# Will this change to a Trainium2 kernel pass its check?

The kernel runs 3 model parts in a row (unet, mamba780, pythia1b) on the 8 cores of one Trainium2 chip. It is written with Tile and Bass and kept as a source tree under src/, which a build step joins into one file. The check builds it, runs it in the instruction-level simulator with the race detector on, and compares the outputs with a reference. The source before the change passes.

## The change

~~~diff
--- a/src/common/consts.py
+++ b/src/common/consts.py
@@ -30,6 +30,7 @@
     g.affine_select(out=by_group, in_=by_group, compare_op=OP.not_equal, fill=1.0, base=0, pattern=[[0, 4], [-1, 4], [0, 8]], channel_multiplier=1)
     g.memset(s.identf[:], 0.0)
     diagonal(nc, s.identf[:], 128, 1.0)
+    g.memset(s.ones[:], 1.0)
     g.memset(s.mhalf[:], -0.5)
     g.memset(s.epsc[:, 0:1], 0.0)
     g.memset(s.epsc[:, 1:2], 1e-6)
@@ -49,7 +50,6 @@
 def third(k):
     nc, s = k.nc, k.s
     g = nc.gpsimd
-    g.memset(s.ones[:], 1.0)
     g.memset(s.onesf[:], 1.0)
     g.memset(s.negmask[:], 0.0)
     g.affine_select(out=s.negmask[:], in_=s.negmask[:], compare_op=OP.is_ge, fill=NEG, base=0, pattern=[[1, 128]], channel_multiplier=-1)
--- a/src/common/exchange.py
+++ b/src/common/exchange.py
@@ -1,6 +1,6 @@
 from contextlib import contextmanager
 from src.common.types import GROUP
-LOCAL = 2
+LOCAL = 3
 @contextmanager
 def opened(k, outs, pieces):
     with k.tc.collective(replica_groups=GROUP, shared_outs=outs, sems=pieces + LOCAL) as cc:
--- a/src/common/stream.py
+++ b/src/common/stream.py
@@ -6,11 +6,17 @@
         for dst, src in parts:
             k.nc.sync.dma_start(out=dst, in_=src).then_inc(k.ring[slot], 16)
         done[(k.ring[slot], 16 * len(parts))] = [tensor[:]]
-def now(k, name, loads, queue=None):
-    done, q = {}, queue or k.nc.sync
+def now(k, name, loads):
+    done = {}
     with k.tc.tile_critical(name=name, done=done):
-        for slot, tensor, parts in loads:
+        issue(k, done, loads)
+def start(k, x, vectors, weights):
+    done = {}
+    with k.tc.tile_critical(name="first_loads", done=done):
+        issue(k, done, x)
+        for slot, tensor, parts in vectors:
             for dst, src in parts:
-                q.dma_start(out=dst, in_=src).then_inc(k.ring[slot], 16)
+                k.nc.scalar.dma_start(out=dst, in_=src).then_inc(k.ring[slot], 16)
             done[(k.ring[slot], 16 * len(parts))] = [tensor[:]]
+        issue(k, done, weights, [(k.ring[slot], 16 * len(parts))])
 
--- /dev/null
+++ b/src/common/warm.py
@@ -0,0 +1,5 @@
+def warm(k, n, bank):
+    for _ in range(n):
+        m = k.nc.tensor.matmul(k.bank(bank), lhsT=k.s.ident[:], rhs=k.s.ones[:, 0:1].broadcast_to([128, 512]), start=True, stop=True)
+    m.then_inc(k.pe, 1)
+
--- a/src/loads.py
+++ b/src/loads.py
@@ -10,9 +10,10 @@
 def by_chunk(w, src):
     return [(w[:], src.rearrange("(c p) n -> p c n", p=128))]
 def start(k):
+    return [(0, k.s.xt, [(k.s.xt[:], k.i["unet_x"][:, :].rearrange("(a p) c -> p a c", p=128))])]
+def first(k):
     s, i = k.s, k.i
-    return [(0, s.xt, [(s.xt[:], i["unet_x"][:, :].rearrange("(a p) c -> p a c", p=128))]),
-            (1, s.wc1, taps(s.wc1, i["unet_w_c1"])),
+    return [(1, s.wc1, taps(s.wc1, i["unet_w_c1"])),
             (2, s.kn, [(s.kn[:], i["pythia1b_k_past"][:, 0].rearrange("b s e -> s b e"))])]
 def conv0(k):
     s, i = k.s, k.i
@@ -26,21 +27,18 @@
             (6, s.wo0, [(s.wo0[:], by_head[0])]), (7, s.wo1, [(s.wo1[:], by_head[1])])]
 def qkv(k):
     s, i = k.s, k.i
-    return [(8, s.wdt, repeated(s.wdt, i["mamba780_w_dt"][:, :])), (9, s.wu, repeated(s.wu, k.own(i["mamba780_w_u"][:, :], 384)))]
+    return [(8, s.wdt, repeated(s.wdt, i["mamba780_w_dt"][:, :])), (9, s.wu, repeated(s.wu, k.own(i["mamba780_w_u"][:, :], 384))),
+            (10, s.wbc, repeated(s.wbc, i["mamba780_w_u"][:, 3072:3328]))]
 def scores(k):
     s, i = k.s, k.i
-    return [(10, s.wbc, repeated(s.wbc, i["mamba780_w_u"][:, 3072:3328])), (11, s.wz, repeated(s.wz, i["mamba780_w_z"][:, :]))]
-def proj(k):
-    s, i = k.s, k.i
-    return [(0, s.wmo, by_chunk(s.wmo, i["mamba780_w_o"][:, :]))]
+    return [(11, s.wz, repeated(s.wz, i["mamba780_w_z"][:, :])), (3, s.pk, by_chunk(s.pk, i["pythia1b_w_k"][:, :])),
+            (4, s.pv, by_chunk(s.pv, i["pythia1b_w_v"][:, :])), (0, s.wmo, by_chunk(s.wmo, i["mamba780_w_o"][:, :]))]
 def project(k):
     s, i = k.s, k.i
-    return [(1, s.pup, by_chunk(s.pup, i["pythia1b_w_up"][:, :])), (3, s.pk, by_chunk(s.pk, i["pythia1b_w_k"][:, :]))]
+    return [(1, s.pup, by_chunk(s.pup, i["pythia1b_w_up"][:, :])), (2, s.po, by_chunk(s.po, i["pythia1b_w_o"][:, :]))]
 def tail(k):
     s, i = k.s, k.i
-    return [(4, s.pv, by_chunk(s.pv, i["pythia1b_w_v"][:, :])), (5, s.val, [(s.val[:], i["pythia1b_v_past"][:, 0].rearrange("b s e -> s b e"))])]
+    return [(5, s.val, [(s.val[:], i["pythia1b_v_past"][:, 0].rearrange("b s e -> s b e"))])]
 def down(k, first, last):
     return [(6 + n, k.s.pdown, [(k.s.pdown[:, 2 * n : 2 * n + 2, :], k.i["pythia1b_w_down"][256 * n : 256 * n + 256, :].rearrange("(c p) n -> p c n", p=128))]) for n in range(first, last)]
-def norm(k):
-    return [*down(k, 1, 4), (0, k.s.po, by_chunk(k.s.po, k.i["pythia1b_w_o"][:, :]))]
 
--- a/src/mamba/intake.py
+++ b/src/mamba/intake.py
@@ -2,27 +2,37 @@
 from src.common.types import FN, OP
 from src.mamba.config import CHUNKS, CUT, D, EPS, ORDER, OUT, T, UH
 def chunk(s, c):
-    return getattr(s, f"xf{c % 5}")[:, c // 5, :] if c < 10 else s.xe[:, c - 10, :]
+    return getattr(s, f"xf{c % 5}")[:, c // 5, :]
+def prepare(k):
+    g, s = k.nc.gpsimd, k.s
+    g.memset(s.sel5[:], 0.0)
+    g.affine_select(out=s.sel5[:], in_=s.sel5[:], compare_op=OP.not_equal, fill=1.0, base=0, pattern=[[-1, 5], [1, 128]], channel_multiplier=-5)
+    g.memset(s.u[:, :, UH - 3 : UH], 0.0)
+    g.memset(s.ones96[:], 1.0)
 def local_moves(k):
     nc, s = k.nc, k.s
-    nc.gpsimd.memset(s.u[:, :, UH - 3 : UH], 0.0)
-    nc.gpsimd.memset(s.ones96[:], 1.0)
-    for c in ORDER[0:10]:
-        n = 26 if c < 6 else 25
-        nc.sync.dma_start(out=s.xe[c // 2 : 5 * (n - 1) + c // 2 + 1 : 5, c % 2, :], in_=chunk(s, c)[0:n])
     nc.sync.dma_start(out=k.y0d[:, 1280:1536], in_=k.y0d[:, 0:256])
     mine = bass.ds(k.pid * OUT, OUT)
     nc.sync.dma_start(out=s.xres24[:], in_=k.y0d[CUT:T, mine])
     nc.sync.dma_start(out=s.xres[:], in_=k.y0d[0:T, mine].rearrange("(a p) c -> p a c", p=128))
     nc.sync.dma_start(out=k.o[0][:, :], in_=k.y0d[:, 0:1280])
+def repeat(k):
+    for n in range(2):
+        for a in range(5):
+            m = k.nc.tensor.matmul(k.bank(n, 128, T), lhsT=k.s.sel5[:, a, :], rhs=chunk(k.s, 2 * a + n)[0:26], start=a == 0, stop=a == 4)
+        m.then_inc(k.pe, 1)
 def gains(k):
     for i, c in enumerate(ORDER):
-        k.nc.vector.tensor_scalar(k.s.xg[:, c, :], chunk(k.s, c), k.s.gamf[:, c : c + 1], None, OP.mult).then_inc(k.dve, 1)
+        if c >= 10:
+            k.nc.vector.wait_ge(k.pe, i)
+        k.nc.vector.tensor_scalar(k.s.xg[:, c, :], chunk(k.s, c) if c < 10 else k.bank(c - 10, 128, T), k.s.gamf[:, c : c + 1], None, OP.mult).then_inc(k.dve, 1)
 def squares(k):
     for i, c in enumerate(ORDER):
         if i >= 4:
             k.nc.scalar.wait_ge(k.pe, i - 3)
-        k.nc.scalar.activation(k.s.sq[:, i % 4, :], chunk(k.s, c), FN.Square).then_inc(k.act, 1)
+        if c >= 10:
+            k.nc.scalar.wait_ge(k.dve, i + 1)
+        k.nc.scalar.activation(k.s.sq[:, i % 4, :], chunk(k.s, c) if c < 10 else k.bank(c - 10, 128, T), FN.Square).then_inc(k.act, 1)
 def summed(k, i):
     k.nc.tensor.wait_ge(k.act, i + 1)
     for tt in range(3):
--- a/src/mamba/plan.py
+++ b/src/mamba/plan.py
@@ -9,7 +9,7 @@
     *[(f"xf{n}", "late", 2560 + 1536 * n, (128, 2, 384), BF) for n in range(5)],
     *[(f"mgall{n}", "late", 6144 * (n % 2), (128, 8, 384), BF) for n in range(3)],
     ("xg", "act", 0, (128, 12, 384), BF),
-    ("xe", "act", 9216, (128, 2, 384), BF),
+    ("sel5", "w_unet", 15616, (26, 5, 128), BF),
     ("act5", "act", 10752, (128, 5, 384), BF),
     ("gate", "act", 14592, (128, 3, 384), BF),
     ("rbc", "act", 16896, (128, 384), F32),
--- a/src/mamba/project.py
+++ b/src/mamba/project.py
@@ -4,9 +4,9 @@
 from src.mamba.config import CHUNKS, CUT, ORDER, T, TAIL, UH
 BANK = (4, 5, 0, 1, 4)
 CONV = (2, 7, 6, 2, 7)
-READY = (11, 12, 16, 18, 21)
+READY = (13, 14, 18, 20, 23)
 SCALED = (15, 16, 17, 18, 26)
-DONE = (19, 20, 22, 23, 25)
+DONE = (21, 22, 24, 25, 27)
 CONV_FREE = (0, 0, 0, 15, 16)
 def taps(k):
     for t in range(5):
@@ -28,6 +28,8 @@
             m = t.matmul(k.bank(CONV[n], 128, T), lhsT=s.dtap[:, n, j, :], rhs=s.u[:, n, UH - 3 + j : UH - 3 + j + T], start=j == 0, stop=j == 3)
         m.then_inc(k.pe, 1)
     for i, c in enumerate(ORDER):
+        if i == 10:
+            intake.repeat(k)
         t.wait_ge(k.dve, i + 1)
         last = [tile(0, c, i), tile(1, c, i), t.matmul(k.bank(6, 96, T), lhsT=s.wdt96[:, c, :], rhs=s.xg[:, c, :], start=i == 0, stop=i == CHUNKS - 1)]
         if i == CHUNKS - 1:
@@ -36,6 +38,7 @@
         if i:
             intake.summed(k, i - 1)
     intake.summed(k, CHUNKS - 1)
+    t.wait_ge(k.act, 12)
     whole(2)
     intake.spread(k)
     whole(3)
@@ -55,14 +58,14 @@
         v.wait_ge(k.pe, READY[n])
         v.tensor_mul(s.u[:, n, UH : UH + T], k.bank(BANK[n], 128, T), s.rbc[:]).then_inc(k.dve, 1)
     intake.gains(k)
-    intake.root(k, pe=15, dve=12)
+    intake.root(k, pe=17, dve=12)
     v.wait_ge(k.act, 13)
     v.tensor_mul(s.rem[:], k.bank(6, 96, T), s.rbc[0:96]).then_inc(k.dve, 1)
     for n in range(4):
         scaled(n)
     steps.running_sum(k, act=14, dve=18)
     scaled(4)
-    v.wait_ge(k.pe, 24)
+    v.wait_ge(k.pe, 26)
     v.tensor_tensor(s.gate24[:], k.bank(5, 128, 3 * TAIL).rearrange("p (n t) -> p n t", n=3), s.rbc[:, CUT:T].unsqueeze(1).broadcast_to([128, 3, TAIL]), OP.mult).then_inc(k.dve, 1)
 def scalar_engine(k):
     s, a = k.s, k.nc.scalar
@@ -70,7 +73,7 @@
         a.wait_ge(k.pe, DONE[n])
         a.activation(s.act5[:, n, :], k.bank(CONV[n], 128, T), FN.Silu).then_inc(k.act, 1)
     intake.squares(k)
-    a.wait_ge(k.pe, 17)
+    a.wait_ge(k.pe, 19)
     a.copy(s.rbc[:], k.bank(3, 128, T)).then_inc(k.act, 1)
     steps.positive(k, dve=14)
     for n in range(4):
@@ -80,10 +83,10 @@
     silu(4)
 def project(k, loads):
     s = k.s
-    x = [getattr(s, f"xf{n}")[:] for n in range(5)] + [s.xe[:]]
-    done = {(k.pe, 25): [s.wu[:], s.wbc[:], s.wz[:], s.wdt96[:], s.dtap[:], s.ones[:], s.identf[:], s.u[:], s.sq[:], s.rt[:], s.xg[:], *k.whole(*range(8))],
-            (k.act, 20): [*x, s.act5[:], s.gate24[:], s.dtv[:], s.sq[:], s.rbc[:], s.dtc[:], *k.whole(2, 6, 7)],
-            (k.dve, 27): [*x, s.xg[:], s.gamf[:], s.u[:], s.rem[:], s.run[:], s.parts[:], s.hi[:], s.rt[:], s.rbc[:], s.gate24[:], s.ones96[:], s.dtc[:], *k.whole(0, 4, 5, 6, 7)],
+    x = [getattr(s, f"xf{n}")[:] for n in range(5)] + [s.sel5[:]]
+    done = {(k.pe, 27): [*x, s.wu[:], s.wbc[:], s.wz[:], s.wdt96[:], s.dtap[:], s.ones[:], s.identf[:], s.u[:], s.sq[:], s.rt[:], s.xg[:], *k.whole(*range(8))],
+            (k.act, 20): [*x[:5], s.act5[:], s.gate24[:], s.dtv[:], s.sq[:], s.rbc[:], s.dtc[:], *k.whole(0, 2, 6, 7)],
+            (k.dve, 27): [*x[:5], s.xg[:], s.gamf[:], s.u[:], s.rem[:], s.run[:], s.parts[:], s.hi[:], s.rt[:], s.rbc[:], s.gate24[:], s.ones96[:], s.dtc[:], *k.whole(0, 4, 5, 6, 7)],
             (k.pool, 1): [s.rt[:], s.mhalf[:]]}
     with k.tc.tile_critical(name="mamba_project", done=done):
         stream.issue(k, done, loads, [(k.dve, 10)])
--- a/src/schedule.py
+++ b/src/schedule.py
@@ -9,8 +9,7 @@
         mamba(k)
         pythia(k)
 def unet(k):
-    stream.now(k, "first_loads", loads.start(k))
-    stream.now(k, "unet_vectors", vectors.residues(k), k.nc.scalar)
+    stream.start(k, loads.start(k), vectors.residues(k), loads.first(k))
     consts.first(k)
     consts.second(k)
     k.read_index()
@@ -30,8 +29,9 @@
     u_at.attend(k, loads.scores(k))
     steps.prepare(k)
     vectors.turn_pythia(k)
+    m_in.prepare(k)
     cache.turn_keys(k, 8, 12, (4, 5))
-    proj.output(k, loads.proj(k))
+    proj.output(k)
 def mamba(k):
     m_in.local_moves(k)
     m_pr.project(k, loads.project(k))
@@ -43,7 +43,7 @@
     ssd.gate(k, 2)
     ssd.grams(k)
 def pythia(k):
-    p_in.norm(k, loads.norm(k))
+    p_in.norm(k, loads.down(k, 1, 4))
     for a in range(2):
         ssd.pair(k, a)
         m_out.send(k, a)
--- a/src/unet/conv.py
+++ b/src/unet/conv.py
@@ -2,6 +2,7 @@
 from src.common.groupnorm import constants, scale_and_bias
 from src.common.types import FN, OP
 from src.common.vectors import UNET
+from src.common.warm import warm
 from src.unet.config import BIAS, SCALE, T, TAPS
 from src.unet.intake import pieces, silu
 ORDER = (1, 0, 2)
@@ -40,8 +41,8 @@
     h, out = pieces(k, src), pieces(k, dst)
     with exchange.opened(k, [p[:] for p in out], 5) as cc:
         used = [*constants(s), *k.whole(0, 2, 7)]
-        done = {(k.pe, 9): [w[:], *(p[:] for p in h), s.qsel[:], s.vrow_u[:], s.rsel[:], s.pb[:], *([s.ident[:], s.x0a[:], s.x0q[:], s.x0b[:]] if which else [])],
-                (k.pool, 1): used}
+        done = {(k.pe, 9): [w[:], *(p[:] for p in h), s.qsel[:], s.vrow_u[:], s.rsel[:], s.pb[:], *([s.x0a[:], s.x0q[:], s.x0b[:]] if which else [])],
+                (k.pe, 10): [s.ident[:], s.ones[:], *k.whole(6)], (k.pool, 1): used}
         if which:
             done |= {(k.dve, 12): [s.hla[:], *used], (k.act, 4): [s.hlb[:], s.x1a[:], s.x1b[:], s.pb[:], *used]}
         else:
@@ -52,6 +53,7 @@
             a.wait_ge(k.pe, 5)
             a.copy(s.pb[:], k.bank(2)).then_inc(k.act, 1)
             scale_and_bias(k, (1, k.bank(1, 128, 128), 6), (0, k.bank(0), 8), vg, vb, pe=8, dve=0, pool=0)
+            warm(k, 14, 6)
             if which:
                 a.wait_ge(k.pe, 7)
                 a.copy(s.x1b[:], k.bank(3, 32)).then_inc(k.act, 1)
--- a/src/unet/intake.py
+++ b/src/unet/intake.py
@@ -2,6 +2,7 @@
 from src.common.groupnorm import constants, scale_and_bias
 from src.common.types import FN
 from src.common.vectors import UNET, turn_residues
+from src.common.warm import warm
 from src.unet.config import BIAS, SCALE, T
 def pieces(k, which):
     return [getattr(k.s, f"h{which}{n}") for n in range(5)]
@@ -17,7 +18,7 @@
     out = pieces(k, "a")
     with exchange.opened(k, [p[:] for p in out], 5) as cc:
         used = [*constants(s), *k.whole(0, 2, 7)]
-        done = {(k.pe, 5): [s.xt[:], s.ident[:], s.vrow_u[:]], (k.act, 3): [s.x0a[:], s.x0b[:], s.x0q[:]], (k.act, 4): [s.hla[:]], (k.act, 5): [s.hlb[:], *used], (k.dve, 12): [*used, *k.whole(6)], (k.pool, 1): used}
+        done = {(k.pe, 5): [s.xt[:], s.vrow_u[:]], (k.pe, 6): [s.ident[:], s.ones[:], *k.whole(5)], (k.act, 3): [s.x0a[:], s.x0b[:], s.x0q[:]], (k.act, 4): [s.hla[:]], (k.act, 5): [s.hlb[:], *used], (k.dve, 12): [*used, *k.whole(6)], (k.pool, 1): used}
         with k.tc.tile_critical(name="unet_intake", done=done):
             for g in range(4):
                 m = t.matmul(k.bank(1, 128, 128)[32 * g : 32 * g + 32], lhsT=s.xt[:, g, 4:160:5], rhs=s.ident[:], start=True, stop=True)
@@ -34,6 +35,7 @@
                 nc.scalar.wait_ge(sem, count)
                 nc.scalar.copy(dst[:], src).then_inc(k.act, 1)
             scale_and_bias(k, (1, k.bank(1, 128, 128), 1), (0, k.bank(0), 2), UNET.index("g_r1"), UNET.index("b_r1"), pe=4, dve=0, pool=0, vectors=4)
+            warm(k, 18, 5)
             silu(k, (11, 12))
         exchange.gather(k, cc, exchange.channels(out, s.hla, s.hlb, T))
 
--- a/src/unet/plan.py
+++ b/src/unet/plan.py
@@ -31,9 +31,9 @@
     ("negm", "act", 39040, (128, 12), BF),
     ("rec", "act", 39072, (128, 12), F32),
     ("vaug", "act", 39168, (128, 4, 3, 66), BF),
-    ("y0a", "act", 33408, (128, 512), BF),
-    ("y0b", "act", 34432, (32, 512), BF),
-    ("y0tok", "act", 35456, (128, 4, 160), BF),
+    ("y0b", "w_unet", 12288, (32, 512), BF),
+    ("y0tok", "w_unet", 13312, (128, 4, 160), BF),
+    ("y0a", "w_unet", 14592, (128, 512), BF),
     ("pt0", "late", 2560, (128, 4, 512), BF),
     ("pt1", "late", 6656, (128, 4, 512), BF),
     ("mixtok0", "w_unet", 0, (128, 4, 64), BF),
--- a/src/unet/proj.py
+++ b/src/unet/proj.py
@@ -1,8 +1,8 @@
-from src.common import exchange, stream
+from src.common import exchange
 from src.common.types import OP
 from src.common.vectors import UNET
 from src.unet.config import T
-def output(k, loads):
+def output(k):
     nc, s = k.nc, k.s
     t, v, a = nc.tensor, nc.vector, nc.scalar
     steps = [(s.wos[:, i, :], s.mixs_all[:].rearrange("p r f -> p (r f)")[:, i * T : i * T + T]) for i in range(4)]
@@ -13,7 +13,6 @@
         done = {(k.pe, 2): [s.wos[:], s.wo0[:], s.wo1[:], s.mixs_all[:], s.mix0_all[:], s.mix1_all[:]], (k.pe, 5): [s.qsel[:], s.pb[:], s.ident[:]],
                 (k.dve, 1): [s.y0a[:]], (k.dve, 2): [s.y0b[:], s.x1a[:], s.x1b[:], s.uvec[:], *k.whole(0, 2)], (k.act, 3): [s.y0tok[:], s.pb[:], *k.whole(2, 4, 5)]}
         with k.tc.tile_critical(name="unet_proj", done=done):
-            stream.issue(k, done, loads, [(k.pe, 1)])
             for lo, hi in ((0, 4), (4, 12), (12, 20)):
                 for n in range(lo, hi):
                     m = t.matmul(k.bank(2)[32 * (n % 4) : 32 * (n % 4) + 32], lhsT=steps[n][0][:, 4:160:5], rhs=steps[n][1], start=n < 4, stop=n >= 16)
~~~

## Review

The change moves tiles, merges loads and adds warm matmuls. In src/unet/plan.py y0a, y0b and y0tok are moved. Which tiles stand at which w_unet, act and late offsets in this plan?

~~~text
$ cat -n src/unet/plan.py | sed -n '1,45p'
1	from src.common.types import BF, F32
2	TENSORS = [
3	    ("wc1", "w_unet", 0, (128, 3, 10, 160), BF),
4	    ("wc2", "w_unet", 9600, (128, 3, 10, 160), BF),
5	    ("wqkv", "w_unet", 19200, (128, 10, 576), BF),
6	    ("wo0", "w_unet", 30720, (64, 8, 160), BF),
7	    ("wo1", "late", 0, (64, 8, 160), BF),
8	    ("wos", "w_unet", 33280, (64, 4, 160), BF),
9	    *[(f"ha{n}", "act", 2048 * n, (128, 2, 512), BF) for n in range(5)],
10	    *[(f"hb{n}", "act", 10240 + 2048 * n, (128, 2, 512), BF) for n in range(5)],
11	    ("mix0_all", "w_unet", 4096, (64, 8, 512), BF),
12	    ("mix1_all", "act", 10240, (64, 8, 512), BF),
13	    ("mixs_all", "act", 18432, (64, 8, 256), BF),
14	    ("x1a", "act", 22528, (128, 512), F32),
15	    ("x1b", "act", 24576, (32, 512), F32),
16	    ("x0a", "act", 26624, (128, 512), BF),
17	    ("x0b", "act", 27648, (32, 512), BF),
18	    ("x0q", "act", 28672, (128, 128), BF),
19	    ("hla", "act", 28928, (128, 512), BF),
20	    ("hlb", "act", 29952, (32, 512), BF),
21	    ("pb", "act", 30976, (128, 512), BF),
22	    ("qtmp", "act", 30976, (64, 256), F32),
23	    ("nrm", "act", 32000, (128, 32), F32),
24	    ("xt", "act", 32128, (128, 4, 160), BF),
25	    ("q0", "act", 33408, (65, 512), BF),
26	    ("q1", "act", 34432, (65, 512), BF),
27	    ("qs", "act", 35456, (65, 256), BF),
28	    ("k0", "act", 35968, (65, 512), BF),
29	    ("k1", "act", 36992, (65, 512), BF),
30	    ("ks", "act", 38016, (65, 512), BF),
31	    ("negm", "act", 39040, (128, 12), BF),
32	    ("rec", "act", 39072, (128, 12), F32),
33	    ("vaug", "act", 39168, (128, 4, 3, 66), BF),
34	    ("y0a", "act", 33408, (128, 512), BF),
35	    ("y0b", "act", 34432, (32, 512), BF),
36	    ("y0tok", "act", 35456, (128, 4, 160), BF),
37	    ("pt0", "late", 2560, (128, 4, 512), BF),
38	    ("pt1", "late", 6656, (128, 4, 512), BF),
39	    ("mixtok0", "w_unet", 0, (128, 4, 64), BF),
40	    ("mixtok1", "w_unet", 512, (128, 4, 64), BF),
41	    ("mixtoks", "w_unet", 1024, (128, 2, 64), BF),
42	    ("mix0", "w_unet", 1280, (64, 512), BF),
43	    ("mix1", "w_unet", 2304, (64, 512), BF),
44	    ("mixs", "w_unet", 3328, (64, 256), BF),
45	]
~~~

In src/mamba/plan.py xe leaves act and sel5 enters w_unet at 15616. Which tiles of this plan stand at which offsets?

~~~text
$ cat -n src/mamba/plan.py | sed -n '1,52p'
1	from src.common.types import BF, F32
2	TENSORS = [
3	    ("wz", "w_mamba", 0, (128, 12, 384), BF),
4	    ("wmo", "w_mamba", 9216, (128, 24, 192), BF),
5	    ("wu", "w_mamba", 18432, (128, 12, 384), BF),
6	    ("wbc", "w_mamba", 27648, (128, 12, 256), BF),
7	    ("wdt", "w_mamba", 33792, (128, 12, 6), BF),
8	    ("wdt96", "w_mamba", 33952, (128, 12, 96), BF),
9	    *[(f"xf{n}", "late", 2560 + 1536 * n, (128, 2, 384), BF) for n in range(5)],
10	    *[(f"mgall{n}", "late", 6144 * (n % 2), (128, 8, 384), BF) for n in range(3)],
11	    ("xg", "act", 0, (128, 12, 384), BF),
12	    ("xe", "act", 9216, (128, 2, 384), BF),
13	    ("act5", "act", 10752, (128, 5, 384), BF),
14	    ("gate", "act", 14592, (128, 3, 384), BF),
15	    ("rbc", "act", 16896, (128, 384), F32),
16	    ("parts", "act", 18432, (96, 384), BF),
17	    ("vdt", "act", 19200, (128, 3, 384), BF),
18	    ("gt", "act", 21504, (128, 768), BF),
19	    ("mloc", "act", 23040, (128, 3, 384), BF),
20	    ("xres", "act", 25344, (128, 3, 192), BF),
21	    ("y1", "act", 26496, (128, 3, 192), BF),
22	    ("u", "act", 27648, (128, 5, 400), BF),
23	    ("sq", "act", 31648, (128, 4, 384), BF),
24	    ("dtv", "act", 34720, (96, 384), F32),
25	    ("run", "act", 36256, (96, 384), F32),
26	    ("rem", "act", 37792, (96, 384), F32),
27	    ("hi", "act", 39328, (96, 384), BF),
28	    ("rt", "act", 40096, (128, 8), F32),
29	    ("dtt", "act", 40128, (128, 3, 6), F32),
30	    ("pexp", "act", 40224, (96, 6, 24), BF),
31	    ("gate24", "act", 40512, (128, 3, 24), F32),
32	    ("xres24", "late", 10240, (24, 192), BF),
33	    ("ones96", "late", 10624, (96, 384), F32),
34	    ("g24", "act", 27648, (128, 3, 24), BF),
35	    ("ex24", "act", 27808, (128, 3, 6, 24), BF),
36	    ("m24", "act", 28672, (128, 3, 6, 24), BF),
37	    ("w24", "act", 29536, (128, 3, 24), F32),
38	    ("q24", "act", 29824, (128, 3, 24), BF),
39	    ("mg24", "act", 29984, (128, 3, 24), BF),
40	    ("ss24", "act", 30144, (1, 24), F32),
41	    ("mg24all", "act", 30240, (128, 8, 72), BF),
42	    ("ss24all", "act", 31392, (8, 24), F32),
43	    ("y1t", "act", 31488, (24, 192), BF),
44	    ("r24", "act", 31872, (24, 2), F32),
45	    ("dx", "act", 27648, (128, 2, 768), BF),
46	    ("mm", "act", 30720, (128, 2, 768), BF),
47	    ("wtmp", "act", 33792, (128, 384), F32),
48	    ("msq", "act", 35328, (128, 384), BF),
49	    ("ssrow", "act", 36096, (128, 3), F32),
50	    ("ssall", "act", 36128, (128, 8, 3), F32),
51	    ("r2", "act", 36224, (128, 6), F32),
52	]
~~~

The changed plans place y0b, y0tok and y0a at w_unet 12288, 13312 and 14592, and sel5 at 15616 up to 16896, inside wc2 (9600 to 19200). In which order do the stages run that use them?

~~~text
$ cat -n src/schedule.py | sed -n '1,59p'
1	from src import loads
2	from src.common import consts, stream, vectors
3	from src.mamba import intake as m_in, output as m_out, project as m_pr, ssd, steps, tail as m_tail
4	from src.pythia import cache, heads, intake as p_in, output as p_out
5	from src.unet import attention as u_at, conv, intake as u_in, proj, qkv as u_qkv
6	def run(k):
7	    with k.tc.manual_schedule():
8	        unet(k)
9	        mamba(k)
10	        pythia(k)
11	def unet(k):
12	    stream.now(k, "first_loads", loads.start(k))
13	    stream.now(k, "unet_vectors", vectors.residues(k), k.nc.scalar)
14	    consts.first(k)
15	    consts.second(k)
16	    k.read_index()
17	    stream.now(k, "unet_biases", vectors.heads(k))
18	    u_in.intake(k)
19	    conv.first(k, loads.conv0(k))
20	    stream.now(k, "mamba_vectors", vectors.mamba(k))
21	    consts.third(k)
22	    vectors.turn_heads(k)
23	    cache.turn_keys(k, 0, 4, (4, 5))
24	    conv.second(k, loads.conv1(k))
25	    stream.now(k, "pythia_vectors", vectors.pythia(k))
26	    vectors.turn_mamba(k)
27	    m_pr.taps(k)
28	    cache.turn_keys(k, 4, 8, (4, 5))
29	    u_qkv.project(k, loads.qkv(k))
30	    u_at.attend(k, loads.scores(k))
31	    steps.prepare(k)
32	    vectors.turn_pythia(k)
33	    cache.turn_keys(k, 8, 12, (4, 5))
34	    proj.output(k, loads.proj(k))
35	def mamba(k):
36	    m_in.local_moves(k)
37	    m_pr.project(k, loads.project(k))
38	    m_tail.tail(k, loads.tail(k))
39	    ssd.gate(k, 0)
40	    m_out.tail(k, loads.down(k, 0, 1))
41	    p_in.receive(k)
42	    ssd.gate(k, 1)
43	    ssd.gate(k, 2)
44	    ssd.grams(k)
45	def pythia(k):
46	    p_in.norm(k, loads.norm(k))
47	    for a in range(2):
48	        ssd.pair(k, a)
49	        m_out.send(k, a)
50	    m_out.part(k, 0)
51	    ssd.pair(k, 2)
52	    m_out.send(k, 2)
53	    heads.heads(k)
54	    p_in.residual(k)
55	    p_out.down(k)
56	    m_out.part(k, 1)
57	    m_out.part(k, 2)
58	    p_out.finish(k)
59	    m_out.finish(k)
~~~

The hazards are tiles sharing bytes, warm matmul banks, shifted counts in project, and LOCAL going from 2 to 3 in src/common/exchange.py. How are the semaphores of a collective used in that file, and which indices depend on LOCAL?

~~~text
$ cat -n src/common/exchange.py | sed -n '1,25p'
1	from contextlib import contextmanager
2	from src.common.types import GROUP
3	LOCAL = 2
4	@contextmanager
5	def opened(k, outs, pieces):
6	    with k.tc.collective(replica_groups=GROUP, shared_outs=outs, sems=pieces + LOCAL) as cc:
7	        yield cc
8	def exchange(k, cc, moves, form):
9	    left, incs = k.nc.gpsimd.remote_dma_broadcast_local_sem_inc, []
10	    for n, (out, in_, pattern, sizes) in enumerate(moves):
11	        mine = cc.sems[n % LOCAL - LOCAL]
12	        if n >= LOCAL:
13	            cc.wait_inc(mine, left, acquire_for_writing=[moves[n - LOCAL][1]], block_collective=True)
14	        incs.append(cc.remote_dma_broadcast_einops(out, in_, remote_sem=cc.sems[n], sizes=sizes, local_sem=mine, **{form: pattern}))
15	    for n in range(max(0, len(moves) - LOCAL), len(moves)):
16	        cc.wait_inc(cc.sems[n % LOCAL - LOCAL], left, acquire_for_writing=[moves[n][1]], block_collective=True)
17	    for n, inc in enumerate(incs):
18	        cc.wait_inc(cc.sems[n], inc, acquire=[moves[n][0]])
19	def gather(k, cc, moves):
20	    exchange(k, cc, moves, "repeat")
21	def scatter(k, cc, moves):
22	    exchange(k, cc, moves, "rearrange")
23	def channels(pieces, a, b, cols):
24	    rows = [a[32 * r : 32 * r + 32, 0:cols] for r in range(4)] + [b[:, 0:cols]]
25	    return [(pieces[r][:, :, 0:cols], rows[r], "R (p c) f -> S (R p) c f", dict(c=2, p=16)) for r in range(5)]
~~~

The changed project.py shifts PE counts by two and waits for Activation at 12. What is the order of PE, Vector and Activation instructions in the unchanged project.py?

~~~text
$ cat -n src/mamba/project.py | sed -n '1,80p'
1	from src.common import stream
2	from src.common.types import FN, OP
3	from src.mamba import intake, steps
4	from src.mamba.config import CHUNKS, CUT, ORDER, T, TAIL, UH
5	BANK = (4, 5, 0, 1, 4)
6	CONV = (2, 7, 6, 2, 7)
7	READY = (11, 12, 16, 18, 21)
8	SCALED = (15, 16, 17, 18, 26)
9	DONE = (19, 20, 22, 23, 25)
10	CONV_FREE = (0, 0, 0, 15, 16)
11	def taps(k):
12	    for t in range(5):
13	        for j in range(4):
14	            k.nc.gpsimd.tensor_scalar(k.s.dtap[:, t, j, :], k.s.ident[:], k.s.vm[:, 4 * t + j : 4 * t + j + 1], None, OP.mult)
15	def tensor_engine(k):
16	    s, t = k.s, k.nc.tensor
17	    def tile(n, c, i):
18	        w, at = (s.wu, 128 * n) if n < 3 else (s.wbc, 128 * (n - 3))
19	        return t.matmul(k.bank(BANK[n], 128, T), lhsT=w[:, c, at : at + 128], rhs=s.xg[:, c, :], start=i == 0, stop=i == CHUNKS - 1)
20	    def whole(n):
21	        for i, c in enumerate(ORDER):
22	            m = tile(n, c, i)
23	        m.then_inc(k.pe, 1)
24	    def conv(n):
25	        t.wait_ge(k.dve, SCALED[n])
26	        t.wait_ge(k.act, CONV_FREE[n])
27	        for j in range(4):
28	            m = t.matmul(k.bank(CONV[n], 128, T), lhsT=s.dtap[:, n, j, :], rhs=s.u[:, n, UH - 3 + j : UH - 3 + j + T], start=j == 0, stop=j == 3)
29	        m.then_inc(k.pe, 1)
30	    for i, c in enumerate(ORDER):
31	        t.wait_ge(k.dve, i + 1)
32	        last = [tile(0, c, i), tile(1, c, i), t.matmul(k.bank(6, 96, T), lhsT=s.wdt96[:, c, :], rhs=s.xg[:, c, :], start=i == 0, stop=i == CHUNKS - 1)]
33	        if i == CHUNKS - 1:
34	            for m in last:
35	                m.then_inc(k.pe, 1)
36	        if i:
37	            intake.summed(k, i - 1)
38	    intake.summed(k, CHUNKS - 1)
39	    whole(2)
40	    intake.spread(k)
41	    whole(3)
42	    conv(0), conv(1)
43	    t.wait_ge(k.dve, SCALED[0])
44	    whole(4)
45	    conv(2), conv(3)
46	    t.wait_ge(k.dve, SCALED[1])
47	    for n in range(3):
48	        for i, c in enumerate(ORDER):
49	            m = t.matmul(k.bank(5, 128, TAIL, TAIL * n), lhsT=s.wz[:, c, 128 * n : 128 * n + 128], rhs=s.xg[:, c, CUT:T], start=i == 0, stop=i == CHUNKS - 1)
50	    m.then_inc(k.pe, 1)
51	    conv(4)
52	def vector_engine(k):
53	    s, v = k.s, k.nc.vector
54	    def scaled(n):
55	        v.wait_ge(k.pe, READY[n])
56	        v.tensor_mul(s.u[:, n, UH : UH + T], k.bank(BANK[n], 128, T), s.rbc[:]).then_inc(k.dve, 1)
57	    intake.gains(k)
58	    intake.root(k, pe=15, dve=12)
59	    v.wait_ge(k.act, 13)
60	    v.tensor_mul(s.rem[:], k.bank(6, 96, T), s.rbc[0:96]).then_inc(k.dve, 1)
61	    for n in range(4):
62	        scaled(n)
63	    steps.running_sum(k, act=14, dve=18)
64	    scaled(4)
65	    v.wait_ge(k.pe, 24)
66	    v.tensor_tensor(s.gate24[:], k.bank(5, 128, 3 * TAIL).rearrange("p (n t) -> p n t", n=3), s.rbc[:, CUT:T].unsqueeze(1).broadcast_to([128, 3, TAIL]), OP.mult).then_inc(k.dve, 1)
67	def scalar_engine(k):
68	    s, a = k.s, k.nc.scalar
69	    def silu(n):
70	        a.wait_ge(k.pe, DONE[n])
71	        a.activation(s.act5[:, n, :], k.bank(CONV[n], 128, T), FN.Silu).then_inc(k.act, 1)
72	    intake.squares(k)
73	    a.wait_ge(k.pe, 17)
74	    a.copy(s.rbc[:], k.bank(3, 128, T)).then_inc(k.act, 1)
75	    steps.positive(k, dve=14)
76	    for n in range(4):
77	        silu(n)
78	    a.wait_ge(k.dve, 27)
79	    a.activation(s.gate24[:], s.gate24[:], FN.Silu).then_inc(k.act, 1)
80	    silu(4)
~~~

The project section calls functions in src/mamba/intake.py whose counts matter. Which increments and waits do gains, squares, summed, spread and root make there?

~~~text
$ cat -n src/mamba/intake.py | sed -n '1,41p'
1	import concourse.bass as bass
2	from src.common.types import FN, OP
3	from src.mamba.config import CHUNKS, CUT, D, EPS, ORDER, OUT, T, UH
4	def chunk(s, c):
5	    return getattr(s, f"xf{c % 5}")[:, c // 5, :] if c < 10 else s.xe[:, c - 10, :]
6	def local_moves(k):
7	    nc, s = k.nc, k.s
8	    nc.gpsimd.memset(s.u[:, :, UH - 3 : UH], 0.0)
9	    nc.gpsimd.memset(s.ones96[:], 1.0)
10	    for c in ORDER[0:10]:
11	        n = 26 if c < 6 else 25
12	        nc.sync.dma_start(out=s.xe[c // 2 : 5 * (n - 1) + c // 2 + 1 : 5, c % 2, :], in_=chunk(s, c)[0:n])
13	    nc.sync.dma_start(out=k.y0d[:, 1280:1536], in_=k.y0d[:, 0:256])
14	    mine = bass.ds(k.pid * OUT, OUT)
15	    nc.sync.dma_start(out=s.xres24[:], in_=k.y0d[CUT:T, mine])
16	    nc.sync.dma_start(out=s.xres[:], in_=k.y0d[0:T, mine].rearrange("(a p) c -> p a c", p=128))
17	    nc.sync.dma_start(out=k.o[0][:, :], in_=k.y0d[:, 0:1280])
18	def gains(k):
19	    for i, c in enumerate(ORDER):
20	        k.nc.vector.tensor_scalar(k.s.xg[:, c, :], chunk(k.s, c), k.s.gamf[:, c : c + 1], None, OP.mult).then_inc(k.dve, 1)
21	def squares(k):
22	    for i, c in enumerate(ORDER):
23	        if i >= 4:
24	            k.nc.scalar.wait_ge(k.pe, i - 3)
25	        k.nc.scalar.activation(k.s.sq[:, i % 4, :], chunk(k.s, c), FN.Square).then_inc(k.act, 1)
26	def summed(k, i):
27	    k.nc.tensor.wait_ge(k.act, i + 1)
28	    for tt in range(3):
29	        m = k.nc.tensor.matmul(k.bank(7, 128, 1, tt), lhsT=k.s.sq[:, i % 4, 128 * tt : 128 * tt + 128], rhs=k.s.ones[:, 0:1], start=i == 0 and tt == 0, stop=i == CHUNKS - 1,
30	                               skip_group_check=True)
31	    m.then_inc(k.pe, 1)
32	def root(k, pe, dve):
33	    k.nc.vector.wait_ge(k.pe, pe)
34	    k.nc.vector.tensor_scalar(k.s.rt[:, 0:3], k.bank(7, 128, 3), 1.0 / D, EPS, OP.mult, OP.add).then_inc(k.dve, 1)
35	    k.nc.gpsimd.wait_ge(k.dve, dve + 1)
36	    k.nc.gpsimd.tensor_tensor(k.s.rt[:, 4:7], k.s.rt[:, 0:3], k.s.mhalf[:].broadcast_to([128, 3]), OP.pow).then_inc(k.pool, 1)
37	def spread(k):
38	    k.nc.tensor.wait_ge(k.pool, 1)
39	    for tt in range(3):
40	        m = k.nc.tensor.matmul(k.bank(3, 128, 128, 128 * tt), lhsT=k.s.rt[:, 4 + tt : 5 + tt].broadcast_to([128, 128]), rhs=k.s.identf[:], start=True, stop=True)
41	    m.then_inc(k.pe, 1)
~~~

Those lines showed the order: proj.output, then local_moves and project, with 15 old PE counts before whole(2). What are ORDER, CHUNKS, CUT and T?

~~~text
$ cat -n src/mamba/config.py | sed -n '1,11p'
1	T = 384
2	D = 1536
3	CHUNKS = 12
4	ORDER = (0, 5, 1, 6, 2, 7, 3, 8, 4, 9, 10, 11)
5	HEADS = 6
6	OUT = 192
7	TAIL = 24
8	CUT = T - TAIL
9	UH = 16
10	EPS = 1e-5
11	PAIRS = ((0, 0, 384), (2, 384, 128), (1, 512, 256))
~~~

ORDER ends in 10, 11, and PE counts 10 and 11 are the two repeats. The changed conv and intake add warm matmuls on bank 6 and bank 5 counted on k.pe. What else increments k.pe, and what uses those banks, in src/unet/conv.py?

~~~text
$ cat -n src/unet/conv.py | sed -n '1,71p'
1	from src.common import exchange, stream
2	from src.common.groupnorm import constants, scale_and_bias
3	from src.common.types import FN, OP
4	from src.common.vectors import UNET
5	from src.unet.config import BIAS, SCALE, T, TAPS
6	from src.unet.intake import pieces, silu
7	ORDER = (1, 0, 2)
8	def step(k, w, piece, r, n, tile):
9	    c, j = n // TAPS, ORDER[n % TAPS]
10	    lo, hi = max(0, 1 - j), T - max(0, j - 1)
11	    for q in range(4) if tile == 0 else ((6 * r + n) % 4,):
12	        m = k.nc.tensor.matmul(k.bank(2 * tile)[32 * q : 32 * q + 32, lo:hi], lhsT=w[:, j, 5 * c + r, 4 if tile else q : 160 : 5],
13	                               rhs=piece[:, c, lo + j - 1 : hi + j - 1], start=False, stop=6 * r + n >= (26 if tile else 29))
14	    return m
15	def tensor_engine(k, which, w, h):
16	    s, t = k.s, k.nc.tensor
17	    for q in range(4):
18	        t.matmul(k.bank(0)[32 * q : 32 * q + 32], lhsT=s.vrow_u[:, q:160:5], rhs=s.rsel[:, which : which + 1].broadcast_to([10, T]), start=True, stop=False)
19	        t.matmul(k.bank(2)[32 * q : 32 * q + 32], lhsT=s.vrow_u[:, 4:160:5], rhs=s.rsel[:, (2 if q else which) : (3 if q else which + 1)].broadcast_to([10, T]), start=True, stop=False)
20	    if which:
21	        t.matmul(k.bank(0), lhsT=s.ident[:], rhs=s.x0a[:], start=False, stop=False)
22	        t.matmul(k.bank(1, 128, 128), lhsT=s.ident[:], rhs=s.x0q[:], start=True, stop=False)
23	        t.matmul(k.bank(3, 32), lhsT=s.ident[0:32, 0:32], rhs=s.x0b[:], start=True, stop=False)
24	    for r, piece in enumerate(h):
25	        for n in range(6):
26	            m = step(k, w, piece, r, n, 1)
27	        m.then_inc(k.pe, 1)
28	        for n in range(6):
29	            if r == 4 and n == 4:
30	                t.wait_ge(k.act, 1)
31	                for g in range(4):
32	                    m = t.matmul(k.bank(1, 128, 128)[32 * g : 32 * g + 32], lhsT=s.qsel[:], rhs=s.pb[:, 128 * g : 128 * g + 128], start=not which, stop=True)
33	                m.then_inc(k.pe, 1)
34	                t.matmul(k.bank(3, 32), lhsT=s.qsel[:], rhs=s.pb[:], start=not which, stop=True).then_inc(k.pe, 1)
35	            m = step(k, w, piece, r, n, 0)
36	    m.then_inc(k.pe, 1)
37	def conv(k, which, w, src, dst, vg, vb, loads):
38	    nc, s, n = k.nc, k.s, k.s.nrm
39	    a = nc.scalar
40	    h, out = pieces(k, src), pieces(k, dst)
41	    with exchange.opened(k, [p[:] for p in out], 5) as cc:
42	        used = [*constants(s), *k.whole(0, 2, 7)]
43	        done = {(k.pe, 9): [w[:], *(p[:] for p in h), s.qsel[:], s.vrow_u[:], s.rsel[:], s.pb[:], *([s.ident[:], s.x0a[:], s.x0q[:], s.x0b[:]] if which else [])],
44	                (k.pool, 1): used}
45	        if which:
46	            done |= {(k.dve, 12): [s.hla[:], *used], (k.act, 4): [s.hlb[:], s.x1a[:], s.x1b[:], s.pb[:], *used]}
47	        else:
48	            done |= {(k.dve, 11): used, (k.act, 2): [s.hla[:]], (k.act, 3): [s.hlb[:], s.pb[:], *used]}
49	        with k.tc.tile_critical(name=f"unet_conv{which}", done=done):
50	            stream.issue(k, done, loads, [(k.pe, 4)])
51	            tensor_engine(k, which, w, h)
52	            a.wait_ge(k.pe, 5)
53	            a.copy(s.pb[:], k.bank(2)).then_inc(k.act, 1)
54	            scale_and_bias(k, (1, k.bank(1, 128, 128), 6), (0, k.bank(0), 8), vg, vb, pe=8, dve=0, pool=0)
55	            if which:
56	                a.wait_ge(k.pe, 7)
57	                a.copy(s.x1b[:], k.bank(3, 32)).then_inc(k.act, 1)
58	                a.wait_ge(k.dve, 4)
59	                a.copy(s.x1a[:], k.bank(0)).then_inc(k.act, 1)
60	                a.wait_ge(k.dve, 11)
61	                a.activation(s.hlb[:], k.bank(3, 32), FN.Identity, bias=n[0:32, BIAS + 1 : BIAS + 2], scale=n[0:32, SCALE + 1 : SCALE + 2]).then_inc(k.act, 1)
62	                nc.vector.wait_ge(k.act, 3)
63	                nc.vector.wait_ge(k.dve, 11)
64	                nc.vector.tensor_scalar(s.hla[:], k.bank(0), n[:, SCALE : SCALE + 1], n[:, BIAS : BIAS + 1], OP.mult, OP.add).then_inc(k.dve, 1)
65	            else:
66	                silu(k, (10, 11))
67	        exchange.gather(k, cc, exchange.channels(out, s.hla, s.hlb, T))
68	def first(k, loads):
69	    conv(k, 0, k.s.wc1, "a", "b", UNET.index("g_r2"), UNET.index("b_r2"), loads)
70	def second(k, loads):
71	    conv(k, 1, k.s.wc2, "b", "a", UNET.index("g_at"), UNET.index("b_at"), loads)
~~~

For the U-Net intake with warm(k, 18, 5): which PE counts, waits and banks does src/unet/intake.py use before the change?

~~~text
$ cat -n src/unet/intake.py | sed -n '1,38p'
1	from src.common import exchange
2	from src.common.groupnorm import constants, scale_and_bias
3	from src.common.types import FN
4	from src.common.vectors import UNET, turn_residues
5	from src.unet.config import BIAS, SCALE, T
6	def pieces(k, which):
7	    return [getattr(k.s, f"h{which}{n}") for n in range(5)]
8	def silu(k, dve):
9	    s, n = k.s, k.s.nrm
10	    for tile, (dst, src) in enumerate(((s.hla, k.bank(0)), (s.hlb, k.bank(3, 32)))):
11	        rows = slice(0, src.shape[0])
12	        k.nc.scalar.wait_ge(k.dve, dve[tile])
13	        k.nc.scalar.activation(dst[:], src, FN.Silu, bias=n[rows, BIAS + tile : BIAS + tile + 1], scale=n[rows, SCALE + tile : SCALE + tile + 1]).then_inc(k.act, 1)
14	def intake(k):
15	    nc, s = k.nc, k.s
16	    t = nc.tensor
17	    out = pieces(k, "a")
18	    with exchange.opened(k, [p[:] for p in out], 5) as cc:
19	        used = [*constants(s), *k.whole(0, 2, 7)]
20	        done = {(k.pe, 5): [s.xt[:], s.ident[:], s.vrow_u[:]], (k.act, 3): [s.x0a[:], s.x0b[:], s.x0q[:]], (k.act, 4): [s.hla[:]], (k.act, 5): [s.hlb[:], *used], (k.dve, 12): [*used, *k.whole(6)], (k.pool, 1): used}
21	        with k.tc.tile_critical(name="unet_intake", done=done):
22	            for g in range(4):
23	                m = t.matmul(k.bank(1, 128, 128)[32 * g : 32 * g + 32], lhsT=s.xt[:, g, 4:160:5], rhs=s.ident[:], start=True, stop=True)
24	            m.then_inc(k.pe, 1)
25	            for g in range(4):
26	                for r in range(4):
27	                    m = t.matmul(k.bank(0, 128, 128, 128 * g)[32 * r : 32 * r + 32], lhsT=s.xt[:, g, r:160:5], rhs=s.ident[:], start=True, stop=True)
28	            m.then_inc(k.pe, 1)
29	            for g in range(4):
30	                m = t.matmul(k.bank(3, 32, 128, 128 * g), lhsT=s.xt[:, g, 4:160:5], rhs=s.ident[:], start=True, stop=True)
31	            m.then_inc(k.pe, 1)
32	            turn_residues(k).then_inc(k.pe, 1)
33	            for dst, src, sem, count in ((s.x0q, k.bank(1, 128, 128), k.dve, 1), (s.x0a, k.bank(0), k.dve, 4), (s.x0b, k.bank(3, 32), k.pe, 3)):
34	                nc.scalar.wait_ge(sem, count)
35	                nc.scalar.copy(dst[:], src).then_inc(k.act, 1)
36	            scale_and_bias(k, (1, k.bank(1, 128, 128), 1), (0, k.bank(0), 2), UNET.index("g_r1"), UNET.index("b_r1"), pe=4, dve=0, pool=0, vectors=4)
37	            silu(k, (11, 12))
38	        exchange.gather(k, cc, exchange.channels(out, s.hla, s.hlb, T))
~~~

Both U-Net stages call scale_and_bias with banks and counts. Which engine increments and waits does src/common/groupnorm.py make, and does it itself raise k.pe and use bank 6?

~~~text
$ cat -n src/common/groupnorm.py | sed -n '1,41p'
1	from src.common.types import OP
2	from src.unet.config import BIAS, GROUP, MG, MV, RSTD, SCALE, ST, VAR
3	def scale_and_bias(k, first, second, vg, vb, pe, dve, pool, vectors=0):
4	    nc, n, start = k.nc, k.s.nrm, dve
5	    v, t = nc.vector, nc.tensor
6	    for i, (tile, ap, ready) in enumerate((first, second)):
7	        st, mv = n[:, ST + 6 * tile : ST + 6 * tile + 6], n[:, MV + 3 * tile : MV + 3 * tile + 3]
8	        v.wait_ge(k.pe, ready)
9	        v.bn_stats(st, ap).then_inc(k.dve, 1)
10	        v.wait_ge(k.dve, dve + 3 * i + 1)
11	        v.bn_aggr(mv[:, 0:2], st).then_inc(k.dve, 1)
12	        v.wait_ge(k.dve, dve + 3 * i + 2)
13	        v.scalar_tensor_tensor(mv[:, 2:3], mv[:, 0:1], mv[:, 0:1], mv[:, 1:2], OP.mult, OP.add).then_inc(k.dve, 1)
14	    if vectors:
15	        v.wait_ge(k.pe, vectors)
16	        v.tensor_copy(k.s.uvec[:], k.bank(6, 128, 32).rearrange("p (n r) -> p r n", n=2)[:, 0:10, :]).then_inc(k.dve, 1)
17	        dve += 1
18	    parts = [(k.s.ga, n[:, MV : MV + 3 : 2]), (k.s.gb, n[:, MV + 3 : MV + 6 : 2])]
19	    t.matmul(k.bank(7, 128, 2), lhsT=k.s.identf[:], rhs=k.s.epsc[:], start=True, stop=False)
20	    for i, tile in enumerate((first[0], second[0])):
21	        t.wait_ge(k.dve, start + 3 * i + 3)
22	        m = t.matmul(k.bank(7, 128, 2), lhsT=parts[tile][0][:], rhs=parts[tile][1], start=False, stop=i == 1)
23	    m.then_inc(k.pe, 1)
24	    mean, square = n[:, GROUP : GROUP + 1], n[:, GROUP + 1 : GROUP + 2]
25	    g, b = k.s.uvec[:, vg, :], k.s.uvec[:, vb, :]
26	    v.wait_ge(k.pe, pe + 1)
27	    v.tensor_copy(n[:, GROUP : GROUP + 2], k.bank(7, 128, 2)).then_inc(k.dve, 1)
28	    v.wait_ge(k.dve, dve + 7)
29	    v.scalar_tensor_tensor(n[:, VAR : VAR + 1], mean, mean, square, OP.mult, OP.subtract, reverse1=True).then_inc(k.dve, 1)
30	    v.tensor_scalar(n[:, MG : MG + 2], g, mean, None, OP.mult).then_inc(k.dve, 1)
31	    nc.gpsimd.wait_ge(k.dve, dve + 8)
32	    nc.gpsimd.tensor_tensor(n[:, RSTD : RSTD + 1], n[:, VAR : VAR + 1], k.s.mhalf[:], OP.pow).then_inc(k.pool, 1)
33	    v.wait_ge(k.dve, dve + 9)
34	    v.wait_ge(k.pool, pool + 1)
35	    rstd = n[:, RSTD : RSTD + 1]
36	    v.tensor_scalar(n[:, SCALE : SCALE + 2], g, rstd, None, OP.mult)
37	    for tile in range(2):
38	        v.scalar_tensor_tensor(n[:, BIAS + tile : BIAS + tile + 1], n[:, MG + tile : MG + tile + 1], rstd, b[:, tile : tile + 1],
39	                               OP.mult, OP.subtract, reverse1=True).then_inc(k.dve, 1)
40	def constants(s):
41	    return [s.nrm[:], s.uvec[:], s.ga[:], s.gb[:], s.mhalf[:], s.identf[:], s.epsc[:]]
~~~

Bank 5 and bank 6 carry separate warm counts 6 and 10. The change moves the memset of ones within consts.py, whose placements are also needed for the warm matmuls. Where do ones and ident stand?

~~~text
$ cat -n src/common/consts.py | sed -n '1,71p'
1	from src.common.types import BF, F32, OP
2	TENSORS = [
3	    ("ident", "const", 0, (128, 128), BF),
4	    ("identf", "const", 256, (128, 128), F32),
5	    ("ones", "const", 768, (128, 128), BF),
6	    ("onesf", "const", 1024, (128, 8), F32),
7	    ("qsel", "const", 1056, (128, 32), BF),
8	    ("epsc", "const", 1120, (128, 2), F32),
9	    ("mhalf", "const", 1152, (128, 1), F32),
10	    ("negmask", "const", 1376, (128, 128), BF),
11	    ("sel", "const", 1632, (96, 6, 128), BF),
12	    ("nsel", "const", 3168, (96, 6), BF),
13	    ("pswap", "const", 3200, (128, 128), F32),
14	    ("dtap", "const", 5184, (128, 5, 4, 128), BF),
15	    ("rsel", "const", 1184, (10, 3), BF),
16	    ("ga", "late", 10752, (128, 128), F32),
17	    ("gb", "late", 11264, (128, 128), F32),
18	    ("gind", "late", 11776, (4, 128), F32),
19	]
20	NEG = -(2.0**100)
21	def diagonal(nc, t, width, fill, shift=0):
22	    nc.gpsimd.affine_select(out=t, in_=t, compare_op=OP.not_equal, fill=fill, base=-shift, pattern=[[-1, width]], channel_multiplier=1)
23	def first(k):
24	    nc, s = k.nc, k.s
25	    g = nc.gpsimd
26	    g.memset(s.ident[:], 0.0)
27	    diagonal(nc, s.ident[:], 128, 1.0)
28	    g.memset(s.gind[:], 0.0)
29	    by_group = s.gind[:].rearrange("g (a b c) -> g a b c", a=4, b=4)
30	    g.affine_select(out=by_group, in_=by_group, compare_op=OP.not_equal, fill=1.0, base=0, pattern=[[0, 4], [-1, 4], [0, 8]], channel_multiplier=1)
31	    g.memset(s.identf[:], 0.0)
32	    diagonal(nc, s.identf[:], 128, 1.0)
33	    g.memset(s.mhalf[:], -0.5)
34	    g.memset(s.epsc[:, 0:1], 0.0)
35	    g.memset(s.epsc[:, 1:2], 1e-6)
36	    g.memset(s.vrow_h[:], 0.0)
37	    nc.tensor.matmul(k.bank(7, 128, 128), lhsT=s.gind[:], rhs=s.gind[:], start=True, stop=True)
38	    nc.vector.tensor_scalar(s.ga[:], k.bank(7, 128, 128), 1.0 / 40, None, OP.mult)
39	    nc.vector.tensor_scalar(s.gb[:], k.bank(7, 128, 128), 1.0 / 160, None, OP.mult)
40	def second(k):
41	    nc, s = k.nc, k.s
42	    g = nc.gpsimd
43	    g.memset(s.qsel[:], 0.0)
44	    for quarter in range(4):
45	        diagonal(nc, s.qsel[:], 32, 1.0, 32 * quarter)
46	    g.memset(s.rsel[:], 0.0)
47	    for n, row in ((0, 2), (0, 3), (1, 6)):
48	        g.affine_select(out=s.rsel[:, n : n + 1], in_=s.rsel[:, n : n + 1], compare_op=OP.not_equal, fill=1.0, base=-row, pattern=[[0, 1]], channel_multiplier=1)
49	def third(k):
50	    nc, s = k.nc, k.s
51	    g = nc.gpsimd
52	    g.memset(s.ones[:], 1.0)
53	    g.memset(s.onesf[:], 1.0)
54	    g.memset(s.negmask[:], 0.0)
55	    g.affine_select(out=s.negmask[:], in_=s.negmask[:], compare_op=OP.is_ge, fill=NEG, base=0, pattern=[[1, 128]], channel_multiplier=-1)
56	    g.memset(s.sel[:], 0.0)
57	    g.memset(s.nsel[:], 0.0)
58	    for part in range(3):
59	        g.affine_select(out=s.sel[:], in_=s.sel[:], compare_op=OP.not_equal, fill=1.0, base=-32 * part, pattern=[[-1, 6], [0, 128]], channel_multiplier=1)
60	        g.affine_select(out=s.nsel[:], in_=s.nsel[:], compare_op=OP.not_equal, fill=-1.0, base=-32 * part, pattern=[[-1, 6]], channel_multiplier=1)
61	    g.memset(s.pswap[:], 0.0)
62	    diagonal(nc, s.pswap[:, 0:32], 32, -1.0, 32)
63	    diagonal(nc, s.pswap[:, 32:64], 32, 1.0, 0)
64	    g.memset(s.headsel[:], 0.0)
65	    by_half = s.headsel[:].rearrange("h a (b e) -> h a b e", b=2)
66	    g.affine_select(out=by_half, in_=by_half, compare_op=OP.not_equal, fill=1.0, base=0, pattern=[[-2, 3], [-1, 2], [0, 64]], channel_multiplier=1)
67	    g.memset(s.dtrow[:], 0.0)
68	    for t in (s.k0, s.k1, s.ks):
69	        g.memset(t[64:65, :], 1.0)
70	    g.memset(s.vaug[:, :, :, 64:65], 1.0)
71	    g.memset(s.vrow_p[:], 0.0)
~~~

The diff moves y0a, y0b and y0tok and takes the load out of unet_proj. Who reads and writes these tiles in proj.py, and how do they reach y0d and the xf pieces?

~~~text
$ cat -n src/unet/proj.py | sed -n '1,48p'
1	from src.common import exchange, stream
2	from src.common.types import OP
3	from src.common.vectors import UNET
4	from src.unet.config import T
5	def output(k, loads):
6	    nc, s = k.nc, k.s
7	    t, v, a = nc.tensor, nc.vector, nc.scalar
8	    steps = [(s.wos[:, i, :], s.mixs_all[:].rearrange("p r f -> p (r f)")[:, i * T : i * T + T]) for i in range(4)]
9	    steps += [(w[:, r, :], mix[:, r, :]) for w, mix in ((s.wo0, s.mix0_all), (s.wo1, s.mix1_all)) for r in range(8)]
10	    xf = [getattr(s, f"xf{n}") for n in range(5)]
11	    rows = k.y0d[:, 0:1280].rearrange("(a p) c -> p a c", p=128)
12	    with exchange.opened(k, [*(p[:] for p in xf), rows], 6) as cc:
13	        done = {(k.pe, 2): [s.wos[:], s.wo0[:], s.wo1[:], s.mixs_all[:], s.mix0_all[:], s.mix1_all[:]], (k.pe, 5): [s.qsel[:], s.pb[:], s.ident[:]],
14	                (k.dve, 1): [s.y0a[:]], (k.dve, 2): [s.y0b[:], s.x1a[:], s.x1b[:], s.uvec[:], *k.whole(0, 2)], (k.act, 3): [s.y0tok[:], s.pb[:], *k.whole(2, 4, 5)]}
15	        with k.tc.tile_critical(name="unet_proj", done=done):
16	            stream.issue(k, done, loads, [(k.pe, 1)])
17	            for lo, hi in ((0, 4), (4, 12), (12, 20)):
18	                for n in range(lo, hi):
19	                    m = t.matmul(k.bank(2)[32 * (n % 4) : 32 * (n % 4) + 32], lhsT=steps[n][0][:, 4:160:5], rhs=steps[n][1], start=n < 4, stop=n >= 16)
20	                if hi == 20:
21	                    m.then_inc(k.pe, 1)
22	                for n in range(lo, hi):
23	                    for q in range(4):
24	                        m = t.matmul(k.bank(0)[32 * q : 32 * q + 32], lhsT=steps[n][0][:, q:160:5], rhs=steps[n][1], start=n == 0, stop=n == 19)
25	            m.then_inc(k.pe, 1)
26	            a.wait_ge(k.pe, 1)
27	            a.copy(s.pb[:], k.bank(2)).then_inc(k.act, 1)
28	            t.wait_ge(k.act, 1)
29	            t.matmul(k.bank(1, 32), lhsT=s.qsel[:], rhs=s.pb[:], start=True, stop=True).then_inc(k.pe, 1)
30	            for tile, (y, x1, ps) in enumerate(((s.y0a, s.x1a, k.bank(0)), (s.y0b, s.x1b, k.bank(1, 32)))):
31	                v.wait_ge(k.pe, 2 + tile)
32	                v.scalar_tensor_tensor(y[:], ps, s.uvec[0 : ps.shape[0], UNET.index("b_o"), tile : tile + 1], x1[:], OP.add, OP.add).then_inc(k.dve, 1)
33	            t.wait_ge(k.dve, 1)
34	            for g in range(4):
35	                m = t.matmul(k.bank(4, 128, 128, g * 128), lhsT=s.y0a[:, g * 128 : g * 128 + 128], rhs=s.ident[:], start=True, stop=True)
36	            m.then_inc(k.pe, 1)
37	            t.wait_ge(k.dve, 2)
38	            for g in range(4):
39	                m = t.matmul(k.bank(5, 128, 32, 32 * g), lhsT=s.y0b[:, g * 128 : g * 128 + 128], rhs=s.ident[0:32, 0:32], start=True, stop=True)
40	            m.then_inc(k.pe, 1)
41	            tok = s.y0tok[:].rearrange("p g (m r) -> p g r m", r=5)
42	            a.wait_ge(k.pe, 4)
43	            for g in range(4):
44	                m = a.copy(tok[:, g, 0:4, :], k.bank(4, 128, 128, g * 128).rearrange("p (r m) -> p r m", r=4))
45	            m.then_inc(k.act, 1)
46	            a.wait_ge(k.pe, 5)
47	            a.copy(tok[:, :, 4, :], k.bank(5, 128, 128).rearrange("p (g m) -> p g m", g=4)).then_inc(k.act, 1)
48	        exchange.gather(k, cc, [*exchange.channels(xf, s.y0a, s.y0b, 384), (rows, s.y0tok[:], "R p a c -> S p a (R c)", None)])
~~~

unet_proj now asks 6 plus 3 semaphores, and these nine stay open. Does the changed kernel build, run and match the reference?

## Verdict

1. The change moves loads, adds warm matmuls, replaces xe by PSUM copies through sel5, moves the y0 tiles and sets LOCAL to 3.
2. In w_unet mix0_all ends at 12288; y0b, y0tok, y0a and sel5 fill 12288, 13312, 14592 and 15616 to 16896, before wqkv at 19200. wc2 is an alias that Tile orders.
3. u's pad bytes end at 27648+3200+32=30880, below pb at 30976. ones96 shares bytes with pt1, ga and gb, ordered the same way.
4. PE counts: nine sums, repeats 10 and 11, sum 12, last tiles 13 to 15, sums 16 and 17, whole(2) 18, spread 19, whole(3) 20, conv 21 and 22, whole(4) 23, then 24 to 27. READY and DONE agree.
5. Gains wait for PE 10 and 11, squares for Vector 11 and 12, and whole(2) for Activation 12, so banks 0 and 1 are ordered without a cycle.
6. Warm ends at PE 6 and 10, listed with banks 5 and 6; ones is filled earlier.
7. Open, and weighing most: unet_proj takes 6+3 semaphores, and the limits on collective semaphores and on broadcasts in flight were not read. Likely both suffice.

Forecast: passes.

## The check

~~~text
tile_stack_unet_mamba780_pythia1b.py: 33 modules, 1478 lines
Relative error of output 0 in the simulator: 3.061e-03
Relative error of output 1 in the simulator: 4.607e-03
Relative error of output 2 in the simulator: 5.397e-03
1 passed
~~~

## What the pass rests on

The check passed with errors of 3.061e-03 to 5.397e-03, so 6 plus 3 semaphores did fit. The new PSUM copies of chunks 10 and 11 rest on the Vector wait in gains for PE 10 and 11. Does the race detector report the read of bank 0 without it?

In src/mamba/intake.py gains waits for PE count 10 before reading bank 0 and count 11 before reading bank 1, the two increments of repeat. Without it the Vector engine can run through its ten SBUF chunks and read bank 0 before the sel5 matmuls write it. The squares of chunks 10 and 11 depend on the same wait, since their own waits are for Vector counts 11 and 12 and for PE counts 7 and 8. The race detector should then report a RaceCondition between a PE write and a Vector or Activation read.

~~~diff
--- a/src/mamba/intake.py
+++ b/src/mamba/intake.py
@@ -23,8 +23,6 @@
         m.then_inc(k.pe, 1)
 def gains(k):
     for i, c in enumerate(ORDER):
-        if c >= 10:
-            k.nc.vector.wait_ge(k.pe, i)
         k.nc.vector.tensor_scalar(k.s.xg[:, c, :], chunk(k.s, c) if c < 10 else k.bank(c - 10, 128, T), k.s.gamf[:, c : c + 1], None, OP.mult).then_inc(k.dve, 1)
 def squares(k):
     for i, c in enumerate(ORDER):
~~~

The build should succeed and the run likely stops with a PsumBankConflict in mamba_project, on bank 0 of PSUM, between the repeat matmuls on PE and the read by Vector in gains.

~~~text
tile_stack_unet_mamba780_pythia1b.py: 33 modules, 1476 lines
E   concourse.bass_interp.WorkerRaceCondition: Worker process crashed during simulation: 2 (exit code 1), 3 (exit code 1), 4 (exit code 1), 6 (exit code 1), 7 (exit code 1)
E   Worker 2 raised bass_rust.PsumBankConflict: PSUM bank conflict (core 1): PE WRITE(bank0) and the earlier DVE READ(bank0) both use PSUM bank 0, partitions 0-31, and nothing orders them: the earlier instruction is DVE instruction #91 and engine PE is only synchronized with DVE instructions through #90. Two engines may not access one 2048-byte PSUM bank within the same 32-partition quadrant at the same time, reads included and whether or not their bytes overlap (here partitions 0-127 on DVE and 0-127 on PE): the bank is one single-ported RAM per partition and the hardware does not arbitrate. On trn2 the NEFF runs to completion and NRT reports TRAINIUM_NC_ERROR_TYPE_PSUM_COLLISION (NRT_EXEC_COMPLETED_WITH_ERR, code 1004), a colliding read can return corrupted data and a colliding Activation or DVE write is mostly dropped; measured for every pairing of a PE write, an Activation read or write and a DVE read or write in one block, clean across quadrants and across banks. Order the two with a semaphore wait, or put them on different banks. (neuron-cc's scheduler fences such pairs, in a p
E   Prior Instruction I-1900 : DVE TensorScalarPtr out=[dt.bfloat16@timed_kernel/xg_191_set+3840:[[4608, 128], [1, 384]]] in=[dt.float32@bank0_set:[[1024, 128], [1, 384]], dt.float32@timed_kernel/gamf_115_set+10:[[12, 128], [1, 1]]] op0=AluOpType.mult reverse0=False op1=AluOpType.bypass reverse1=False apply_transpose=False is_tensor_scalar_addr=False is_scalar_tensor_tensor=False is_tensor_tensor_scan=False negate_second_output=False  update:S[dve]++1 layer=timed_kernel
E   Current Instruction I-1751 :  PE Matmult wait:S[DMAHOSTGEN0_88]>=32 out=[dt.float32@bank0_set:[[1024, 128], [1, 384]]] in=[dt.bfloat16@timed_kernel/xf0_183_set:[[768, 26], [1, 384]], dt.bfloat16@timed_kernel/sel5_192_set:[[640, 26], [1, 128]]] start_tensor_calc=True stop_tensor_calc=False tile_size=(32, 128) tile_position=(0, 0)  layer=timed_kernel
E   Prior READ AP: PhysicalAccessPattern(ap=[[1024, 128], [1, 384]], offset=0, dtype=dt.float32, dynamic_ap_info=None, memref='bank0', memsetref='bank0_set', shape_register=None, bass_ap=None)
E   Current WRITE AP: PhysicalAccessPattern(ap=[[1024, 128], [1, 384]], offset=0, dtype=dt.float32, dynamic_ap_info=None, memref='bank0', memsetref='bank0_set', shape_register=None, bass_ap=None)
E   Prior Instruction Traceback:
E     File "test_sim_stack_unet_mamba780_pythia1b.py", line 1161, in test_tile_stack_unet_mamba780_pythia1b
E       _rtest()
E     File "test_sim_stack_unet_mamba780_pythia1b.py", line 867, in test_tile_stack_unet_mamba780_pythia1b
E       _ret = tile_stack_unet_mamba780_pythia1b_kernel(tc, ins, outs)
E     File "src/main.py:27, in tile_stack_unet_mamba780_pythia1b_kernel
E       schedule__run(k)
E     File "src/schedule.py:9, in schedule__run
E       schedule__mamba(k)
E     File "src/schedule.py:37, in schedule__mamba
E       mamba_project__project(k, loads__project(k))
E     File "src/mamba/project.py:94, in mamba_project__project
E       mamba_project__vector_engine(k)
E     File "src/mamba/project.py:60, in mamba_project__vector_engine
E       mamba_intake__gains(k)
E     File "src/mamba/intake.py:26, in mamba_intake__gains
E       k.nc.vector.tensor_scalar(k.s.xg[:, c, :], mamba_intake__chunk(k.s, c) if c < 10 else k.bank(c - 10, 128, mamba_config__T), k.s.gamf[:, c : c + 1], None, common_types__OP.mult).then_inc(k.dve, 1)
E   Current Instruction Traceback:
E     File "test_sim_stack_unet_mamba780_pythia1b.py", line 1161, in test_tile_stack_unet_mamba780_pythia1b
E       _rtest()
E     File "test_sim_stack_unet_mamba780_pythia1b.py", line 867, in test_tile_stack_unet_mamba780_pythia1b
E       _ret = tile_stack_unet_mamba780_pythia1b_kernel(tc, ins, outs)
E     File "src/main.py:27, in tile_stack_unet_mamba780_pythia1b_kernel
E       schedule__run(k)
E     File "src/schedule.py:9, in schedule__run
E       schedule__mamba(k)
E     File "src/schedule.py:37, in schedule__mamba
E       mamba_project__project(k, loads__project(k))
E     File "src/mamba/project.py:93, in mamba_project__project
E       mamba_project__tensor_engine(k)
E     File "src/mamba/project.py:32, in mamba_project__tensor_engine
E       mamba_intake__repeat(k)
E     File "src/mamba/intake.py:22, in mamba_intake__repeat
E       m = k.nc.tensor.matmul(k.bank(n, 128, mamba_config__T), lhsT=k.s.sel5[:, a, :], rhs=mamba_intake__chunk(k.s, 2 * a + n)[0:26], start=a == 0, stop=a == 4)
E   (The other workers' errors are in this exception's `raised`, and on stderr.)
1 failed
~~~

## Why

In the changed src/mamba/intake.py, repeat fills PSUM banks 0 and 1 by PE matmuls from sel5 and the xf tiles; its two increments bring k.pe to 10 and 11. gains waits for these counts before Vector reads bank 0 and bank 1. The version with both waits passed. With both removed and nothing else changed, worker 2 raised PsumBankConflict: nothing ordered a PE write to bank 0 and an earlier Vector read. This bears out the wait for bank 0; it does not test bank 1 alone, nor the moved tiles, the warm matmuls or LOCAL = 3.

To carry away: where gains read chunks 10 and 11 from PSUM, the version with the PE waits passed and the one without them failed, while the source before the change read them from xe and passed without such waits.

Read before the verdict: src/unet/plan.py:1-45, src/mamba/plan.py:1-52, src/schedule.py:1-59, src/common/exchange.py:1-25, src/mamba/project.py:1-80, src/mamba/intake.py:1-41, src/mamba/config.py:1-11, src/unet/conv.py:1-71, src/unet/intake.py:1-38, src/common/groupnorm.py:1-41, src/common/consts.py:1-71, src/unet/proj.py:1-48.
